# Will this change to a Trainium2 kernel pass its check?

The kernel runs 3 model parts in a row (siglip, confl, internlm) on the 8 cores of one Trainium2 chip. It is written with Tile and Bass and kept as a source tree under src/, which a build step joins into one file. The check builds it, runs it in the instruction-level simulator with the race detector on, and compares the outputs with a reference. The source before the change passes.

## The change

~~~diff
--- a/src/common/plan.py
+++ b/src/common/plan.py
@@ -44,12 +44,12 @@
     yield chain(86272, 94464, ("normS", BF, 128, 4, 288), ("normL", BF, 128, 8, 256))
     yield chain(94880, 128480, ("sw_qkv", BF, 128, 3, 9, 144), ("sw_o", BF, 128, 2, 1152), ("sw_up", BF, 128, 9, 538), ("sw_down", BF, 128, 5, 1152))
     yield chain(94464, 102656, ("v0", BF, 128, 32, 128))
-    yield chain(102656, 110848, ("iw_o", BF, 128, 2, 2048))
+    yield chain(102656, 110848, ("v1", BF, 128, 32, 128))
     yield chain(112096, 128480, ("v2", BF, 128, 32, 128), ("v3", BF, 128, 32, 128))
     yield chain(128480, 175584, ("cw_f1up", BF, 128, 8, 512), ("cw_f1down", BF, 128, 4, 1024), ("cw_qkv", BF, 128, 3, 8, 128), ("cw_o", BF, 128, 1, 1024),
                 ("cw_pw1", BF, 128, 2, 8, 128), ("cw_pw2", BF, 128, 1, 1024), ("cw_f2up", BF, 128, 8, 512), ("cw_f2down", BF, 128, 4, 1024))
     yield chain(128480, 144864, ("iw_qkv", BF, 128, 16, 512))
-    yield chain(144864, 153056, ("v1", BF, 128, 32, 128))
+    yield chain(144864, 153056, ("iw_o", BF, 128, 2, 2048))
     yield chain(175584, SLAB, ("kTc", BF, 128, 128, 128))
     yield chain(191968, 208352, ("rowT", BF, 1, 2048), ("sg_qkv", BF, 128, 3, 9, 144))
 def tables():
--- a/src/internlm/plan.py
+++ b/src/internlm/plan.py
@@ -1,8 +1,8 @@
-KEYS = 43
-W = KEYS + 7
-WO = W + 6
-KEY = (*range(KEYS, KEYS + 7), W + 7)
-VALS = (KEYS - 1, W + 9, W + 8, W + 10)
+FIRST = 43
+KEY = (*range(FIRST, FIRST + 5), FIRST + 14, FIRST + 15, FIRST + 16)
+W = FIRST + 8
+VALS = (FIRST + 5, FIRST + 6, FIRST + 7, FIRST + 17)
+WO = FIRST + 18
 KB, VB = 16, 32
 def vectors(vec, row, ins):
     for t in range(2):
--- a/src/prologue.py
+++ b/src/prologue.py
@@ -1,4 +1,5 @@
 from src.common import consts, vectors
+from src.common.exchange import ARRIVE
 from src.confl import plan as cplan
 from src.internlm import plan as iplan
 from src.siglip import entry, qkv
@@ -27,20 +28,27 @@
     nc.tensor.wait_ge(s.col_act, 1)
     vectors.columns(nc, a, vs, a["rowS"], ps, loaded, s.vec_pe, slice(18, None))
 def later(nc, a, s, stream, ins):
-    nc.sync.wait_ge(s.v_pe, 4)
+    wait = lambda sem, n: nc.sync.wait_ge(sem, ARRIVE * n)
+    wait(s.gat[0], 1)
+    iplan.keys(nc, a, stream, ins, range(2))
+    wait(s.sct[0][1], 2)
+    nc.sync.wait_ge(s.vec_pe, 3)
+    iplan.keys(nc, a, stream, ins, range(2, 5))
+    wait(s.sct[1][1], 2)
     iplan.values(nc, a, stream, ins, 0)
-    iplan.keys(nc, a, stream, ins, range(2))
-    nc.sync.wait_ge(s.vec_pe, 3)
-    nc.sync.wait_ge(s.up_pe, 1)
-    iplan.keys(nc, a, stream, ins, range(2, 7))
-    nc.sync.wait_ge(s.gat[1], 48)
+    wait(s.sct[0][1], 3)
+    iplan.values(nc, a, stream, ins, 1)
+    wait(s.sct[1][1], 3)
+    iplan.values(nc, a, stream, ins, 2)
+    wait(s.gat[1], 3)
     iplan.weights(nc, a, stream, ins)
+    iplan.keys(nc, a, stream, ins, range(5, 7))
+    wait(s.sct[1][1], 4)
+    iplan.keys(nc, a, stream, ins, range(7, 8))
+    wait(s.gat[1], 4)
+    iplan.values(nc, a, stream, ins, 3)
+    wait(s.gat[1], 6)
     iplan.last(nc, a, stream, ins)
-    iplan.keys(nc, a, stream, ins, range(7, 8))
-    iplan.values(nc, a, stream, ins, 2)
-    nc.sync.wait_ge(s.dn_pe, 40)
-    nc.sync.wait_ge(s.conv, 16)
-    iplan.values(nc, a, stream, ins, 1)
 def columns(nc, a, s, vt, vc):
     vectors.columns(nc, a, vt, a["rowT"], a.f32(4, vt.w), (s.vec_in3, 16 * len(vt.loads)), s.vec_pe)
     vectors.keep(nc, a.f32(4, vt.w), a["taps"][:, :], (s.vec_pe, 3), s.vec_dve)
--- a/src/schedule.py
+++ b/src/schedule.py
@@ -116,8 +116,7 @@
         send()
     key(7)
     warm(nc, a, 16, 0)
-def tail(nc, a, s, stream, ins, full):
-    iplan.values(nc, a, stream, ins, 3)
+def tail(nc, a, s, full):
     outputs.send(nc, s, full[2], a["y1_1"][:, :], 0, s.yout1)
     table(nc, a, ACT.Exp, 5)
     iqkv.project(nc, a, s, 6)
@@ -148,7 +147,7 @@
         prologue.first(nc, a, s, stream, ins, vs, vc, vt)
         prologue.later(nc, a, s, stream, ins)
         blocks(nc, a, s, stream, vs, vc, vt, full)
-        tail(nc, a, s, stream, ins, full)
+        tail(nc, a, s, full)
         mix.values(nc, a, s, stream)
         mix.project(nc, a, s, stream)
         mix.collect(nc, a, s)
--- a/src/siglip/plan.py
+++ b/src/siglip/plan.py
@@ -1,5 +1,5 @@
 from src.siglip.config import DH
-X0, X1, X2, X3, WQ, WK, WV, WO, UP, DOWN, DOWN_T, BO, BD, GM, BM = range(15)
+X0, X1, X2, X3, WQ, WK, WV, UP, DOWN, DOWN_T, WO, BO, BD, GM, BM = range(15)
 def vectors(vec, ins):
     g = lambda n: ins[f"siglip_{n}"]
     for n in ("b_a", "g_a"):
@@ -20,11 +20,11 @@
 def load_rest(nc, a, s, stream, ins):
     g = lambda n: ins[f"siglip_{n}"]
     put = lambda i, out, in_: stream.load(nc.sync, i, out, in_)
-    nc.sync.wait_ge(s.zero, 1)
-    put(WO, a["sw_o"][0:DH, :, :], g("w_o").rearrange("(h p) n -> p h n", p=DH))
     put(UP, a["sw_up"][:, :, :], rows(g("w_up"), 9))
     put(DOWN, a["sw_down"][:, 0:4, :], rows(g("w_down")[0:512, :], 4))
     put(DOWN_T, a["sw_down"][0:26, 4, :], g("w_down")[512:538, :])
+    nc.sync.wait_ge(s.zero, 1)
+    put(WO, a["sw_o"][0:DH, :, :], g("w_o").rearrange("(h p) n -> p h n", p=DH))
     for i, n in ((BO, "b_o"), (BD, "b_down"), (GM, "g_m"), (BM, "b_m")):
         put(i, a["brow"][:, i - BO, :], g(n).rearrange("(g w) -> g w", g=4))
 
~~~

## Review

The diff swaps the slots of v1 and iw_o in src/common/plan.py and reorders the loads in src/prologue.py. What does src/common/plan.py place at 94464 to 110848 and at 144864 to 153056, so which tiles share bytes with v0, v1 and iw_o?

~~~text
$ cat -n src/common/plan.py | sed -n '1,75p'
1	from concourse import mybir
2	BF, F = mybir.dt.bfloat16, mybir.dt.float32
3	SLAB = 208896
4	def chain(o, end, *items):
5	    out = {}
6	    for name, dtype, *shape in items:
7	        n = 4 if dtype == F else 2
8	        for s in shape[1:]:
9	            n *= s
10	        out[name] = (o, shape, dtype)
11	        o += -(-n // 32) * 32
12	    assert o <= end, (items[0][0], o, end)
13	    return out
14	def constants():
15	    yield chain(0, 2176, ("ident", BF, 128, 128), ("sel", BF, 128, 2, 32), ("gsum", F, 128, 128), ("selg", BF, 4, 128),
16	                ("perm", BF, 128, 128), ("fold", F, 128, 32), ("ident32", F, 128, 128), ("junk", F, 128, 8), ("ones", F, 128, 1))
17	    yield chain(2176, 11072, ("biasA", BF, 128, 9), ("gainA", F, 128, 9), ("colC", BF, 128, 96), ("vecS", F, 128, 64),
18	                ("vecC", F, 128, 96), ("taps", F, 128, 17), ("brow", BF, 4, 8, 288), ("qkvb", F, 128, 6), ("biasL", BF, 128, 4, 256))
19	def owner():
20	    both = lambda name, dtype, n: ((name + "0", dtype, 128, n), (name + "1", dtype, 128, n))
21	    yield chain(11072, 22528, ("xown", F, 128, 2, 288), *both("xn", BF, 288), *both("tmp", F, 288), ("normO", BF, 128, 2, 256),
22	                *both("hsend", BF, 288), ("st", F, 128, 2, 6), ("mv", F, 128, 2, 2), ("tot", F, 128, 2, 4), ("nw", F, 128, 2, 2, 4),
23	                *both("y0_", BF, 288), *both("y1_", BF, 256), ("y2", BF, 128, 256))
24	def exchange():
25	    both = lambda name, *shape: ((name + "0", BF, *shape), (name + "1", BF, *shape))
26	    yield chain(22528, 55296, *both("hall", 128, 8, 288), *both("part", 128, 2, 1152), *both("recv", 128, 2, 1152), *both("hid", 128, 5, 256))
27	    yield chain(22528, 50176, ("h1", BF, 128, 9, 512), ("xnat", BF, 128, 4, 1152), ("xn1_0", BF, 128, 1152), ("xn1_1", BF, 128, 1152),
28	                ("st1", F, 128, 4, 3, 6), ("mv1", F, 128, 4, 2), ("nx1", F, 128, 2, 2), ("nw1", F, 128, 2, 2, 2), ("x64", BF, 64, 1152))
29	    yield chain(50176, 55296, ("y2all", BF, 128, 8, 256))
30	def scratch():
31	    yield chain(55296, 67776, ("qT", BF, 128, 2, 512), ("kT", BF, 128, 2, 512), ("V", BF, 128, 4, 144), ("P", BF, 128, 3, 512),
32	                ("PT", BF, 128, 2, 512), ("mixT", BF, 128, 2, 512), ("sm", F, 128, 4, 4))
33	    yield chain(55296, 67776, ("rowS", BF, 1, 5632))
34	    yield chain(67776, 86272, ("cs", BF, 128, 2, 4, 32), ("cexp", BF, 128, 8, 128), ("cosT", BF, 128, 512), ("sinT", BF, 128, 512),
35	                ("swap", BF, 128, 128), ("diag", BF, 128, 15, 128), ("uT", BF, 128, 526), ("qraw", BF, 128, 512), ("kraw", BF, 128, 512),
36	                ("vraw", BF, 128, 2, 256), ("rt", F, 128, 2, 256), ("sig", F, 128, 2, 256), ("cst", F, 128, 4, 6), ("cmv", F, 128, 4, 2),
37	                ("csq", F, 128, 2, 4), ("ctot", F, 128, 2, 4), ("cstall", F, 128, 8, 8), ("cn", BF, 128, 4, 128))
38	    yield chain(68288, 70336, ("inverse", BF, 128, 3, 128))
39	    yield chain(77536, 86272, ("rowL", BF, 4, 10, 256))
40	    yield chain(67776, 86272, ("it1", F, 128, 256), ("it2", F, 128, 128), ("rot", F, 128, 128), ("prod", F, 128, 256), ("vT", BF, 128, 128),
41	                ("vN", BF, 128, 128), ("qI", BF, 128, 128, 2), ("sT", F, 128, 256), ("im", F, 128, 4), ("isum", F, 128, 8),
42	                ("iP", F, 128, 2, 128), ("iPb", BF, 128, 2, 128), ("idiag", BF, 128, 2, 128), ("iPT", BF, 128, 128, 2), ("mixI", BF, 128, 256))
43	def weights():
44	    yield chain(86272, 94464, ("normS", BF, 128, 4, 288), ("normL", BF, 128, 8, 256))
45	    yield chain(94880, 128480, ("sw_qkv", BF, 128, 3, 9, 144), ("sw_o", BF, 128, 2, 1152), ("sw_up", BF, 128, 9, 538), ("sw_down", BF, 128, 5, 1152))
46	    yield chain(94464, 102656, ("v0", BF, 128, 32, 128))
47	    yield chain(102656, 110848, ("iw_o", BF, 128, 2, 2048))
48	    yield chain(112096, 128480, ("v2", BF, 128, 32, 128), ("v3", BF, 128, 32, 128))
49	    yield chain(128480, 175584, ("cw_f1up", BF, 128, 8, 512), ("cw_f1down", BF, 128, 4, 1024), ("cw_qkv", BF, 128, 3, 8, 128), ("cw_o", BF, 128, 1, 1024),
50	                ("cw_pw1", BF, 128, 2, 8, 128), ("cw_pw2", BF, 128, 1, 1024), ("cw_f2up", BF, 128, 8, 512), ("cw_f2down", BF, 128, 4, 1024))
51	    yield chain(128480, 144864, ("iw_qkv", BF, 128, 16, 512))
52	    yield chain(144864, 153056, ("v1", BF, 128, 32, 128))
53	    yield chain(175584, SLAB, ("kTc", BF, 128, 128, 128))
54	    yield chain(191968, 208352, ("rowT", BF, 1, 2048), ("sg_qkv", BF, 128, 3, 9, 144))
55	def tables():
56	    for part in (constants, owner, exchange, scratch, weights):
57	        yield from part()
~~~

Placement answered: sw_o lies at 102656 to 107264 and sw_up starts at 107264, so the new v1 overlays both; the new iw_o at 144864 to 153056 overlays cw_qkv and cw_o; kTc from 191968 overlays rowT and sg_qkv. In which order does src/prologue.py, named by the diff, load tiles on nc.sync, and with which waits?

~~~text
$ cat -n src/prologue.py | sed -n '1,60p'
1	from src.common import consts, vectors
2	from src.confl import plan as cplan
3	from src.internlm import plan as iplan
4	from src.siglip import entry, qkv
5	from src.siglip import plan as splan
6	def first(nc, a, s, stream, ins, vs, vc, vt):
7	    splan.vectors(vs, ins)
8	    vectors.load(nc.scalar, vs, a["rowS"], s.vec_in)
9	    splan.load(nc, a, stream, ins)
10	    consts.make(nc, a, s)
11	    nc.sync.wait_ge(*stream.at(splan.WV))
12	    splan.load_rest(nc, a, s, stream, ins)
13	    pid = nc.sync.partition_id()
14	    cplan.load(nc, a, stream, ins, pid)
15	    cplan.vectors(vc, vt, ins, pid)
16	    iplan.vectors(vc, vt, ins)
17	    vectors.load(nc.sync, vt, a["rowT"], s.vec_in3)
18	    vectors.load_columns(nc.sync, vc, a["colC"], s.vec_in2)
19	    nc.tensor.wait_ge(s.con_dve, 1)
20	    ps, loaded = a.f32(7, vs.w), (s.vec_in, 16 * len(vs.loads))
21	    vectors.columns(nc, a, vs, a["rowS"], ps, loaded, s.vec_pe, slice(0, 18))
22	    nc.scalar.wait_ge(s.vec_pe, 1)
23	    nc.scalar.copy(a["biasA"][:, :], ps[:, 0:9])
24	    nc.scalar.copy(a["gainA"][:, :], ps[:, 9:18]).then_inc(s.col_act, 1)
25	    qkv.clear(nc, a, s)
26	    entry.residual_load(nc, a, s, ins, nc.gpsimd.partition_id())
27	    nc.tensor.wait_ge(s.col_act, 1)
28	    vectors.columns(nc, a, vs, a["rowS"], ps, loaded, s.vec_pe, slice(18, None))
29	def later(nc, a, s, stream, ins):
30	    nc.sync.wait_ge(s.v_pe, 4)
31	    iplan.values(nc, a, stream, ins, 0)
32	    iplan.keys(nc, a, stream, ins, range(2))
33	    nc.sync.wait_ge(s.vec_pe, 3)
34	    nc.sync.wait_ge(s.up_pe, 1)
35	    iplan.keys(nc, a, stream, ins, range(2, 7))
36	    nc.sync.wait_ge(s.gat[1], 48)
37	    iplan.weights(nc, a, stream, ins)
38	    iplan.last(nc, a, stream, ins)
39	    iplan.keys(nc, a, stream, ins, range(7, 8))
40	    iplan.values(nc, a, stream, ins, 2)
41	    nc.sync.wait_ge(s.dn_pe, 40)
42	    nc.sync.wait_ge(s.conv, 16)
43	    iplan.values(nc, a, stream, ins, 1)
44	def columns(nc, a, s, vt, vc):
45	    vectors.columns(nc, a, vt, a["rowT"], a.f32(4, vt.w), (s.vec_in3, 16 * len(vt.loads)), s.vec_pe)
46	    vectors.keep(nc, a.f32(4, vt.w), a["taps"][:, :], (s.vec_pe, 3), s.vec_dve)
47	    vectors.keep(nc, a["colC"][:, 0 : vc.w], a["vecC"][:, 0 : vc.w], (s.vec_in2, 16 * len(vc.loads)), s.vec_dve)
48	    for eng in (nc.scalar, nc.vector):
49	        eng.wait_ge(s.vec_dve, 3)
~~~

The diff rewrites later and tail, and src/schedule.py holds tail and blocks. What order do the engines follow there, and which loads go out after prologue.later, so that the points at which sw_o, sw_up, cw_qkv and cw_o are last read can be placed against the new waits?

~~~text
$ cat -n src/schedule.py | sed -n '1,80p'
1	from concourse import mybir
2	from src import prologue
3	from src.common import outputs, own, plan, vectors
4	from src.common.arena import Arena
5	from src.common.sems import Sems
6	from src.common.stream import Stream
7	from src.common.warm import table, warm
8	from src.confl import attn, chain, conv, ff, tables
9	from src.confl import plan as cplan
10	from src.confl import qkv as cqkv
11	from src.internlm import keys, mix, scores, spread
12	from src.internlm import plan as iplan
13	from src.internlm import qkv as iqkv
14	from src.siglip import attn as sattn
15	from src.siglip import chain as schain
16	from src.siglip import ff as sff
17	from src.siglip import start
18	ACT = mybir.ActivationFunctionType
19	BF = mybir.dt.bfloat16
20	def blocks(nc, a, s, stream, vs, vc, vt, full):
21	    S, C = (lambda n: a["vecS"][:, vs.col[n] :]), (lambda n: a["vecC"][:, vc.col[n] :])
22	    C1 = lambda n: C(n)[:, 0:1]
23	    key = lambda c: keys.chunk(nc, a, s, stream, c, (4, 7))
24	    got = lambda h, k, factor: chain.collect(nc, a, s, h, k, factor)
25	    take = lambda h: chain.handover(nc, a, s, h, 1, 288)
26	    go = lambda h, k, n: chain.settle(nc, a, s, h, k, n)
27	    out = lambda h, k: own.launch(nc, a, s, h, k, 256)
28	    def finish():
29	        vectors.keep(nc, a.f32(7, vs.w), a["vecS"][:, 0 : vs.w], (s.vec_pe, 2), s.vec_dve)
30	        for eng in (nc.scalar, nc.vector, nc.tensor):
31	            eng.wait_ge(s.vec_dve, 1)
32	    start.run(nc, a, s, stream, S("b_q"), finish)
33	    sattn.run(nc, a, s, stream)
34	    table(nc, a, ACT.Gelu_apprx_tanh, 0)
35	    schain.collect(nc, a, s, 0)
36	    schain.settle(nc, a, s, 0)
37	    own.launch(nc, a, s, 0, 0, 288)
38	    nc.tensor.wait_ge(s.at_x, 4)
39	    tables.norms(nc, a, s, stream)
40	    nc.vector.wait_ge(s.tab_act, 11)
41	    nc.tensor.wait_ge(s.tab_act, 11)
42	    prologue.columns(nc, a, s, vt, vc)
43	    schain.collect(nc, a, s, 1)
44	    up_bias = a["vecS"][:, vs.col["b_up"] : vs.col["b_up"] + 4], S("b_up_t")
45	    sff.up(nc, a, s, stream, 0, up_bias, {0: lambda: schain.settle(nc, a, s, 1), 1: lambda: own.launch(nc, a, s, 1, 0, 288)})
46	    tables.expand(nc, a, s, stream, a["taps"])
47	    cqkv.clear(nc, a, s)
48	    sff.down(nc, a, s, stream, 0, {})
49	    sff.up(nc, a, s, stream, 1, up_bias, {3: lambda: take(0), 4: lambda: go(0, 1, 0)})
50	    sff.down(nc, a, s, stream, 1, {1: lambda: out(0, 1)})
51	    table(nc, a, ACT.Silu, 1)
52	    tables.turn(nc, a, s)
53	    up1 = lambda h, hooks: ff.up(nc, a, s, stream, h, "f1", 10 + 4 * h, 2, C("b_f1up"), cplan.F1UP, hooks)
54	    down1 = lambda h, hooks: ff.down(nc, a, s, stream, h, "f1", 10 + 4 * h, (24 + 4 * h, 18 + 4 * h, 6), cplan.F1DOWN, hooks)
55	    up1(0, {2: lambda: take(1), 3: lambda: go(1, 1, 0)})
56	    down1(0, {0: lambda: out(1, 1)})
57	    nc.tensor.wait_ge(s.tab_dve, 3)
58	    key(0)
59	    up1(1, {1: lambda: got(0, 2, 0.5), 2: lambda: go(0, 2, 1), 3: lambda: own.launch(nc, a, s, 0, 2, 256, False)})
60	    down1(1, {})
61	    cqkv.project(nc, a, s, stream, 0, 3, (26, 6), C1, {1: lambda: got(1, 2, 0.5), 2: lambda: go(1, 2, 1)})
62	    out(1, 2)
63	    cqkv.rotate(nc, a, s, 0)
64	    cqkv.project(nc, a, s, stream, 1, 3, (26, 6), C1)
65	    table(nc, a, ACT.Exp, 2)
66	    cqkv.rotate(nc, a, s, 1)
67	    for h in range(2):
68	        outputs.send(nc, s, full[0], a[f"y0_{h}"][:, :], h, s.yout0)
69	    attn.run(nc, a, s, stream, 8, 4, (32, 26, 6))
70	    table(nc, a, ACT.Sigmoid, 3)
71	    for h in range(2):
72	        got(h, 3, 1.0)
73	        go(h, 3, 2)
74	        out(h, 3)
75	    key(1)
76	    nc.tensor.wait_ge(s.dn_act, 30)
77	    nc.tensor.wait_ge(s.dn_dve, 10)
78	    conv.glu(nc, a, s, stream, 0, 4, C1)
79	    key(2)
80	    conv.glu(nc, a, s, stream, 1, 4, C1)
~~~

The loads after prologue.first are those of later, on nc.sync with the old waits v_pe, vec_pe, up_pe, gat[1], dn_pe and conv, and values 3, which the source before the change issues in tail; blocks runs siglip, then confl ff, qkv, attn, conv. The diff renumbers KEY, VALS, W, WO: which indices do weights, last, keys and values in src/internlm/plan.py pass to stream.load, in which order?

~~~text
$ cat -n src/internlm/plan.py | sed -n '1,45p'
1	KEYS = 43
2	W = KEYS + 7
3	WO = W + 6
4	KEY = (*range(KEYS, KEYS + 7), W + 7)
5	VALS = (KEYS - 1, W + 9, W + 8, W + 10)
6	KB, VB = 16, 32
7	def vectors(vec, row, ins):
8	    for t in range(2):
9	        vec.add(f"ilm_g{t}", ins["internlm_g_a"][1024 * t : 1024 * t + 1024], 8)
10	    for n in ("cos", "sin"):
11	        row.add(n, ins[f"internlm_{n}"][0, :], starts=(0, 64))
12	def keys(nc, a, stream, ins, chunks):
13	    src = ins["internlm_k_past"].rearrange("b k s e -> s (b k) e")
14	    for c in chunks:
15	        stream.load(nc.sync, KEY[c], a["kTc"][:, KB * c : KB * c + KB, :], src[:, KB * c : KB * c + KB, :])
16	def values(nc, a, stream, ins, c):
17	    src = ins["internlm_v_past"].rearrange("b k s e -> s (b k) e")
18	    stream.load(nc.sync, VALS[c], a[f"v{c}"][:, :, :], src[:, VB * c : VB * c + VB, :])
19	def weights(nc, a, stream, ins):
20	    lo, i = 0, W
21	    for n in ("w_q", "w_k", "w_v"):
22	        w = ins[f"internlm_{n}"]
23	        for t in range(2):
24	            out = a["iw_qkv"][:, 8 * t : 8 * t + 8, lo : lo + w.shape[1]]
25	            stream.load(nc.sync, i, out, w[1024 * t : 1024 * t + 1024, :].rearrange("(p c) n -> p c n", c=8))
26	            i += 1
27	        lo += w.shape[1]
28	def last(nc, a, stream, ins):
29	    stream.load(nc.sync, WO, a["iw_o"][:, :, :], ins["internlm_w_o"].rearrange("(g p) n -> p g n", p=128))
~~~

New indices: keys 43 to 47, values 48, 49, 50, weights 51 to 56, keys 57, 58, 59, value 60, WO 61; the old lowest, VALS[0], was 42, so 42 is no longer used here. Does src/common/stream.py, imported by schedule.py, map indices to semaphores so that a skipped index or the changed order alters a count?

~~~text
$ cat -n src/common/stream.py | sed -n '1,50p'
1	RING = 16
2	class Stream:
3	    def __init__(self, tc):
4	        self.ring = [tc.alloc_semaphore(f"load{i}") for i in range(RING)]
5	    def at(self, i):
6	        return self.ring[i % RING], 16 * (i // RING + 1)
7	    def load(self, eng, i, out, in_):
8	        if i >= RING:
9	            eng.wait_ge(self.ring[i % RING], 16 * (i // RING))
10	        eng.dma_start(out=out, in_=in_).then_inc(self.ring[i % RING], 16)
~~~

Load i waits for ring[i % 16] at 16*(i//16), so index 58, the new KEY[6], needs indices 10, 26 and 42 to have landed, or it blocks nc.sync. prologue.py runs cplan.load before later: does src/confl/plan.py issue index 42 itself, and what are its indices, tiles and waits?

~~~text
$ cat -n src/confl/plan.py | sed -n '1,60p'
1	from concourse import bass
2	from src.confl.config import TAPS
3	(F1UP, F1DOWN, WQ, WK, WV, WO, COS, SIN, B_F1, B_O, PW1U, PW1G, PW2, B_PW2, F2UP, F2DOWN, B_F2, NORMS) = range(15, 33)
4	ROW = {"b_f1down": (B_F1, 4), "b_o": (B_O, 5), "b_pw2": (B_PW2, 6), "b_f2down": (B_F2, 7)}
5	NORM = ("f1", "a", "c", "f2", "out")
6	def vectors(vec, row, ins, pid):
7	    g = lambda n: ins[f"confl_{n}"]
8	    for n in ("b_f1up", "b_f2up"):
9	        vec.add(n, g(n), 4)
10	    for n in ("b_q", "b_k", "b_v", "g_dw", "b_dw"):
11	        vec.add(n, g(n))
12	    for i, n in enumerate(("b_u", "b_gate")):
13	        vec.add(n, g("b_pw1")[bass.ds(pid * 128 + 1024 * i, 128)])
14	    row.add("taps", g("taps").rearrange("j c -> (j c)"), 1, TAPS)
15	def rows(w, k):
16	    return w.rearrange("(p c) n -> p c n", c=k)
17	def load(nc, a, stream, ins, pid):
18	    g = lambda n: ins[f"confl_{n}"]
19	    put = lambda i, out, in_: stream.load(nc.sync, i, out, in_)
20	    row = lambda n: put(ROW[n][0], a["brow"][:, ROW[n][1], 0:256], g(n).rearrange("(g w) -> g w", g=4))
21	    put(F1UP, a["cw_f1up"][:, :, :], rows(g("w_f1up"), 8))
22	    put(F1DOWN, a["cw_f1down"][:, :, :], rows(g("w_f1down"), 4))
23	    for i, n in enumerate("qkv"):
24	        put(WQ + i, a["cw_qkv"][:, i, :, :], rows(g(f"w_{n}"), 8))
25	    put(WO, a["cw_o"][:, :, :], rows(g("w_o"), 1))
26	    for i, n in enumerate(("cos", "sin")):
27	        put(COS + i, a["cs"][:, i, :, :], g(n).rearrange("(p t) e -> p t e", t=4))
28	    row("b_f1down")
29	    row("b_o")
30	    for i in range(2):
31	        put(PW1U + i, a["cw_pw1"][:, i, :, :], rows(g("w_pw1"), 8)[:, :, bass.ds(pid * 128 + 1024 * i, 128)])
32	    put(PW2, a["cw_pw2"][:, :, :], rows(g("w_pw2"), 1))
33	    row("b_pw2")
34	    put(F2UP, a["cw_f2up"][:, :, :], rows(g("w_f2up"), 8))
35	    put(F2DOWN, a["cw_f2down"][:, :, :], rows(g("w_f2down"), 4))
36	    row("b_f2down")
37	    for i, n in enumerate(NORM):
38	        for j in range(2):
39	            put(NORMS + 2 * i + j, a["rowL"][:, 2 * i + j, :], g(("g_", "b_")[j] + n).rearrange("(g w) -> g w", g=4))
~~~

Confl's load issues 15 to 31 and NORMS 32 to 41, so not 42. Old VALS[0] = 43 - 1 = 42 was the source of ring[10]'s third step; KEY[6] = 58 still waits for 48 there. Does any other place in src issue a stream load, touch the ring, or wait by an index such as 42?

~~~text
$ grep -rnE 'stream\.load\(|\.ring|alloc_semaphore|stream\.at|put = |Stream\(|RING|iplan\.[A-Z]' src
src/prologue.py:11:    nc.sync.wait_ge(*stream.at(splan.WV))
src/schedule.py:142:    s, stream = Sems(tc), Stream(tc)
src/internlm/mix.py:14:            t.wait_ge(*stream.at(plan.VALS[part]))
src/internlm/mix.py:21:    t.wait_ge(*stream.at(plan.WO))
src/internlm/plan.py:15:        stream.load(nc.sync, KEY[c], a["kTc"][:, KB * c : KB * c + KB, :], src[:, KB * c : KB * c + KB, :])
src/internlm/plan.py:18:    stream.load(nc.sync, VALS[c], a[f"v{c}"][:, :, :], src[:, VB * c : VB * c + VB, :])
src/internlm/plan.py:25:            stream.load(nc.sync, i, out, w[1024 * t : 1024 * t + 1024, :].rearrange("(p c) n -> p c n", c=8))
src/internlm/plan.py:29:    stream.load(nc.sync, WO, a["iw_o"][:, :, :], ins["internlm_w_o"].rearrange("(g p) n -> p g n", p=128))
src/internlm/qkv.py:12:        v.wait_ge(*stream.at(plan.W + 2 * i + t))
src/internlm/keys.py:5:    t.wait_ge(*stream.at(plan.KEY[c]))
src/common/stream.py:1:RING = 16
src/common/stream.py:4:        self.ring = [tc.alloc_semaphore(f"load{i}") for i in range(RING)]
src/common/stream.py:6:        return self.ring[i % RING], 16 * (i // RING + 1)
src/common/stream.py:8:        if i >= RING:
src/common/stream.py:9:            eng.wait_ge(self.ring[i % RING], 16 * (i // RING))
src/common/stream.py:10:        eng.dma_start(out=out, in_=in_).then_inc(self.ring[i % RING], 16)
src/common/sems.py:13:            setattr(self, n, tc.alloc_semaphore(n))
src/common/sems.py:15:            setattr(self, n, [tc.alloc_semaphore(f"{n}{h}") for h in range(2)])
src/common/sems.py:17:            setattr(self, n, tc.alloc_semaphore(n, fresh=True))
src/confl/ff.py:7:    mlp.up(nc, a, s, h, n, K, lambda c, m: cols[:, c, m, :], FF, ACT.Silu, lambda m: bias[:, m : m + 1], arrived, stream.at(load), hooks)
src/confl/ff.py:11:    mlp.down(nc, a, s, h, pieces, D, lhs, FF, a[f"cw_{f}down"], ready, stream.at(load), False, hooks, later=later)
src/confl/tables.py:9:        v.wait_ge(*stream.at(plan.COS + i))
src/confl/tables.py:34:    loaded = [stream.at(plan.NORMS + i) for i in range(10)] + [stream.at(i) for i, _ in plan.ROW.values()]
src/confl/attn.py:17:    mlp.down(nc, a, s, h, pieces, D, lhs, [128], a["cw_o"], [(s.at_x, outs + 2 * h + 2)], stream.at(plan.WO), True, {})
src/confl/plan.py:19:    put = lambda i, out, in_: stream.load(nc.sync, i, out, in_)
src/confl/conv.py:16:        t.wait_ge(*stream.at(plan.PW1U + i))
src/confl/conv.py:65:    mlp.down(nc, a, s, h, pieces, D, lhs, [128], a["cw_pw2"], [(s.cv_act, h + 1)], stream.at(plan.PW2), True, hooks)
src/confl/qkv.py:14:        t.wait_ge(*stream.at(plan.WQ + i))
src/siglip/ff.py:9:    mlp.up(nc, a, s, h, 5 * h, K, w, FF, ACT.Gelu_apprx_tanh, lambda m: bias[0][:, m : m + 1] if m < 4 else bias[1][:, 0:1], 1, stream.at(plan.UP), hooks)
src/siglip/ff.py:13:    nc.tensor.wait_ge(*stream.at(plan.DOWN_T))
src/siglip/ff.py:14:    mlp.down(nc, a, s, h, (12 + 6 * h, 6 + 6 * h, 6), D, lhs, FF, a["sw_down"], ready, stream.at(plan.DOWN), False, hooks)
src/siglip/start.py:5:            entry.statistics(nc, a, 2 * pair + j, stream.at(plan.X0 + 2 * pair + j))
src/siglip/attn.py:19:    loaded = [stream.at(i) for i in (plan.BO, plan.BD, plan.GM, plan.BM)]
src/siglip/attn.py:29:    mlp.down(nc, a, s, h, (6 * h, 3 * h, 3 * h), D, lhs, [128, 128], a["sw_o"], ready, stream.at(plan.WO), True, {})
src/siglip/plan.py:17:        stream.load(nc.sync, X0 + t, a["xnat"][:, t, :], x[:, t, :])
src/siglip/plan.py:19:        stream.load(nc.sync, WQ + i, a["sw_qkv"][:, i, :, :], rows(g(n), 9))
src/siglip/plan.py:22:    put = lambda i, out, in_: stream.load(nc.sync, i, out, in_)
src/siglip/qkv.py:16:        t.wait_ge(*stream.at(plan.WQ + i))
src/siglip/qkv.py:24:    nc.vector.wait_ge(*stream.at(plan.WQ + i))
src/siglip/qkv.py:29:    nc.scalar.wait_ge(*stream.at(plan.WK))
~~~

The list shows stream.load in siglip/plan.py, confl/plan.py and internlm/plan.py, and the ring touched in stream.py; the printed load calls hold no 42 in the changed numbering. Open from the diff: who increments sct, gat and zero, and who uses sw_down, sw_o, sw_up, so that a race ahead of KEY[6] can be judged?

~~~text
$ grep -rnE 's\.zero|\bsct\b|\bgat\b|ARRIVE|"sw_(o|up|down)"|sg_qkv|\.load = |\bring\b' src
src/prologue.py:36:    nc.sync.wait_ge(s.gat[1], 48)
src/schedule.py:114:    nc.gpsimd.wait_ge(s.gat[1], 96)
src/internlm/mix.py:2:from src.common.exchange import ARRIVE
src/internlm/mix.py:34:    sem, rounds = ((s.sct[1][0], 7), (s.sct[1][1], 7), (s.conv, 2), (s.free, 2))[n]
src/internlm/mix.py:35:    return sem, ARRIVE * rounds
src/internlm/spread.py:29:    exchange.gather(nc, s, a["hall1"][:, :, 0:256], a["hsend1"][:, 0:256], s.gat[1])
src/internlm/qkv.py:3:from src.common.exchange import ARRIVE
src/internlm/qkv.py:25:    t.wait_ge(s.gat[1], ARRIVE * arrived)
src/common/stream.py:4:        self.ring = [tc.alloc_semaphore(f"load{i}") for i in range(RING)]
src/common/stream.py:6:        return self.ring[i % RING], 16 * (i // RING + 1)
src/common/stream.py:9:            eng.wait_ge(self.ring[i % RING], 16 * (i // RING))
src/common/stream.py:10:        eng.dma_start(out=out, in_=in_).then_inc(self.ring[i % RING], 16)
src/common/mlp.py:3:from src.common.exchange import ARRIVE
src/common/mlp.py:7:    t.wait_ge(s.gat[h], ARRIVE * arrived)
src/common/mlp.py:48:    exchange.scatter(nc, s, a[f"recv{h}"][:, u : u + 1, 0:D], a[f"part{h}"][:, u : u + 1, 0:D], s.sct[h][u])
src/common/plan.py:45:    yield chain(94880, 128480, ("sw_qkv", BF, 128, 3, 9, 144), ("sw_o", BF, 128, 2, 1152), ("sw_up", BF, 128, 9, 538), ("sw_down", BF, 128, 5, 1152))
src/common/plan.py:54:    yield chain(191968, 208352, ("rowT", BF, 1, 2048), ("sg_qkv", BF, 128, 3, 9, 144))
src/common/own.py:3:from src.common.exchange import ARRIVE
src/common/own.py:11:        t.wait_ge(s.sct[h][u], ARRIVE * (k + 1))
src/common/own.py:52:    exchange.gather(nc, s, a[f"hall{h}"][:, :, 0:W], a[f"hsend{h}"][:, 0:W], s.gat[h])
src/common/own.py:54:        nc.gpsimd.wait_ge(s.gat[h], ARRIVE * (k + 1))
src/common/exchange.py:1:ARRIVE = 16
src/common/exchange.py:8:    assert i.ins.remote_sem_inc() == ARRIVE, i.ins.remote_sem_inc()
src/common/sems.py:18:        self.gat, self.sct = (self.gat0, self.gat1), ((self.sct00, self.sct01), (self.sct10, self.sct11))
src/confl/conv.py:3:from src.common.exchange import ARRIVE
src/confl/conv.py:14:    t.wait_ge(s.gat[h], ARRIVE * arrived)
src/confl/conv.py:45:    v.wait_ge(s.conv, ARRIVE)
src/confl/qkv.py:3:from src.common.exchange import ARRIVE
src/confl/qkv.py:12:    t.wait_ge(s.gat[h], ARRIVE * arrived)
src/siglip/ff.py:7:    cols = a["sw_up"][:, :, 0:512].rearrange("p c (q m) -> p c m q", m=4)
src/siglip/ff.py:8:    w = lambda c, m: cols[:, c, m, :] if m < 4 else a["sw_up"][:, c, 512:538]
src/siglip/ff.py:14:    mlp.down(nc, a, s, h, (12 + 6 * h, 6 + 6 * h, 6), D, lhs, FF, a["sw_down"], ready, stream.at(plan.DOWN), False, hooks)
src/siglip/attn.py:15:    nc.gpsimd.wait_ge(s.free, exchange.ARRIVE)
src/siglip/attn.py:29:    mlp.down(nc, a, s, h, (6 * h, 3 * h, 3 * h), D, lhs, [128, 128], a["sw_o"], ready, stream.at(plan.WO), True, {})
src/siglip/plan.py:23:    nc.sync.wait_ge(s.zero, 1)
src/siglip/plan.py:24:    put(WO, a["sw_o"][0:DH, :, :], g("w_o").rearrange("(h p) n -> p h n", p=DH))
src/siglip/plan.py:25:    put(UP, a["sw_up"][:, :, :], rows(g("w_up"), 9))
src/siglip/plan.py:26:    put(DOWN, a["sw_down"][:, 0:4, :], rows(g("w_down")[0:512, :], 4))
src/siglip/plan.py:27:    put(DOWN_T, a["sw_down"][0:26, 4, :], g("w_down")[512:538, :])
src/siglip/qkv.py:9:    for n in ("sw_o", "qT", "kT", "mixT"):
(46 lines in all)
~~~

own.py line 11 and mlp.py line 48 handle sct and own.py line 52 handles gat, in multiples of ARRIVE = 16; siglip/qkv.py line 9 names sw_o for clearing. What in src/siglip/qkv.py sets zero, and who reads sg_qkv or sw_qkv there, so that the earlier UP and DOWN loads and keys 5 and 6 can be judged?

~~~text
$ cat -n src/siglip/qkv.py | sed -n '1,60p'
1	from concourse import mybir
2	from src.siglip import plan
3	from src.siglip.config import DH, HEADS, K, QKV, SCALE
4	ALU = mybir.AluOpType
5	ACT = mybir.ActivationFunctionType
6	BANKS = (4, 7, 5, 6)
7	def clear(nc, a, s):
8	    nc.gpsimd.wait_ge(s.vec_pe, 2)
9	    for n in ("sw_o", "qT", "kT", "mixT"):
10	        x = nc.gpsimd.memset(a[n][64:128, :, :], 0.0)
11	    x.then_inc(s.zero, 1)
12	def fold(nc, a, s, stream):
13	    t, w, ps, bias = nc.tensor, a["sw_qkv"], a.f32(0, 6), a["biasA"]
14	    t.wait_ge(s.col_act, 1)
15	    for i in range(3):
16	        t.wait_ge(*stream.at(plan.WQ + i))
17	        for hd in range(HEADS):
18	            out = ps[0:DH, 2 * i + hd : 2 * i + hd + 1]
19	            for c in range(K):
20	                x = t.matmul(out, w[:, i, c, hd * DH : hd * DH + DH], bias[:, c : c + 1], start=c == 0, stop=c == K - 1, skip_group_check=True)
21	    x.then_inc(s.fold_pe, 1)
22	def scale(nc, a, s, stream, i):
23	    nc.vector.wait_ge(s.col_act, 1)
24	    nc.vector.wait_ge(*stream.at(plan.WQ + i))
25	    gain = a["gainA"][:, :].unsqueeze(2).broadcast_to([128, K, QKV])
26	    nc.vector.tensor_tensor(a["sg_qkv"][:, i, :, :], a["sw_qkv"][:, i, :, :], gain, ALU.mult).then_inc(s.fold_w, 1)
27	def scale_k(nc, a, s, stream):
28	    nc.scalar.wait_ge(s.col_act, 1)
29	    nc.scalar.wait_ge(*stream.at(plan.WK))
30	    for c in range(K):
31	        x = nc.scalar.activation(a["sg_qkv"][:, 1, c, :], a["sw_qkv"][:, 1, c, :], ACT.Copy, scale=a["gainA"][:, c : c + 1])
32	    x.then_inc(s.fold_k, 1)
33	def biases(nc, a, s, rows):
34	    nc.vector.wait_ge(s.fold_pe, 1)
35	    nc.vector.tensor_tensor(a["qkvb"][0:DH, :], a.f32(0, 6)[0:DH, :], rows[0:DH, 0:6], ALU.add).then_inc(s.fold_dve, 1)
36	def keys(nc, a, s, h):
37	    t, h1, w = nc.tensor, a["h1"], a["sg_qkv"]
38	    t.wait_ge(s.n1_act, 2 * h + 2)
39	    t.wait_ge(s.n1_evd, 2 * h + 2)
40	    for g in range(4):
41	        i, hd = g // 2, g % 2
42	        t.wait_ge(*((s.fold_w, 1), (s.fold_k, 1))[i])
43	        ps = a.f32(BANKS[g])[0:DH, h * 256 : h * 256 + 256]
44	        for c in range(K):
45	            x = t.matmul(ps, w[:, i, c, hd * DH : hd * DH + DH], h1[:, c, h * 256 : h * 256 + 256], start=c == 0, stop=c == K - 1, skip_group_check=True)
46	        x.then_inc(s.qk_pe, 1)
47	def keep(nc, a, s):
48	    nc.vector.wait_ge(s.fold_dve, 1)
49	    for eng in (nc.vector, nc.scalar, nc.tensor):
50	        eng.wait_ge(s.zero, 1)
51	    for g in range(4):
52	        i, hd = g // 2, g % 2
53	        ps, b = a.f32(BANKS[g])[0:DH, :], a["qkvb"][0:DH, g : g + 1]
54	        if i:
55	            nc.scalar.wait_ge(s.fold_dve, 1)
56	            nc.scalar.wait_ge(s.qk_pe, 5 + g)
57	            nc.scalar.activation(a["kT"][0:DH, hd, :], ps, ACT.Identity, bias=b).then_inc(s.qk_act, 1)
58	        else:
59	            nc.vector.wait_ge(s.qk_pe, 5 + g)
60	            nc.vector.tensor_scalar(a["qT"][0:DH, hd, :], ps, b, SCALE, ALU.add, ALU.mult).then_inc(s.qk_dve, 1)
~~~

qkv.py line 10 clears sw_o rows 64 to 128 among sw_o, qT, kT and mixT, so the earlier UP and DOWN loads miss that memset; sg_qkv feeds matmuls at lines 37 to 45. In schedule.py past line 80, which engine waits stand behind KEY[6] and the later loads, and does anything else feed ring[10]?

~~~text
$ cat -n src/schedule.py | sed -n '80,156p'
80	    conv.glu(nc, a, s, stream, 1, 4, C1)
81	    table(nc, a, ACT.Silu, 4)
82	    nc.tensor.wait_ge(s.kt_act, 6)
83	    conv.taps(nc, a, s)
84	    iqkv.angles(nc, a)
85	    for c in (3, 4):
86	        keys.chunk(nc, a, s, stream, c, (2, 3))
87	    conv.norm(nc, a, s, C1)
88	    nc.tensor.wait_ge(s.kt_act, 10)
89	    for j, h in enumerate((1, 0)):
90	        conv.project(nc, a, s, stream, h, (40 + 4 * j, 30 + 2 * j, 10 + 2 * j), {})
91	    nc.tensor.wait_ge(s.cv_dve, 4)
92	    for h in (1, 0):
93	        got(h, 4, 1.0)
94	        go(h, 4, 3)
95	        out(h, 4)
96	        key(6 - h)
97	    up2 = lambda j, h, hooks: ff.up(nc, a, s, stream, h, "f2", 18 + 4 * j, 5, C("b_f2up"), cplan.F2UP, hooks)
98	    down2 = lambda j, h, hooks, later=None: ff.down(nc, a, s, stream, h, "f2", 18 + 4 * j, (48 + 4 * j, 34 + 4 * j, 14), cplan.F2DOWN, hooks, later)
99	    for t in range(2):
100	        iqkv.fold(nc, a, s, stream, C(f"ilm_g{t}"), t)
101	    up2(0, 1, {})
102	    down2(0, 1, {})
103	    up2(1, 0, {3: lambda: got(1, 5, 0.5)})
104	    def last_norm():
105	        own.average(nc, a, s, 1, 5)
106	        chain.final(nc, a, s, 1, 5)
107	        spread.square(nc, a, s)
108	    def last_spread():
109	        spread.average(nc, a, s, 11)
110	        spread.normalize(nc, a, s)
111	    rest = []
112	    down2(1, 0, {0: last_norm, 2: last_spread}, rest)
113	    spread.launch(nc, a, s)
114	    nc.gpsimd.wait_ge(s.gat[1], 96)
115	    for send in rest:
116	        send()
117	    key(7)
118	    warm(nc, a, 16, 0)
119	def tail(nc, a, s, stream, ins, full):
120	    iplan.values(nc, a, stream, ins, 3)
121	    outputs.send(nc, s, full[2], a["y1_1"][:, :], 0, s.yout1)
122	    table(nc, a, ACT.Exp, 5)
123	    iqkv.project(nc, a, s, 6)
124	    iqkv.rotate(nc, a, s)
125	    scores.cached(nc, a, s, lambda: own.total(nc, a, s, 0, 5, 256))
126	    scores.softmax(nc, a, s, lambda: own.update(nc, a, s, 0, 5, 256, 0.5))
127	    nc.sync.wait_ge(s.yout0, 16 * 8)
128	    nc.sync.wait_ge(s.il_pe, 8)
129	    nc.sync.nop().then_inc(s.fin, 1)
130	    nc.scalar.wait_ge(s.yout1, 16 * 4)
131	    nc.scalar.nop().then_inc(s.fin1, 1)
132	    own.average(nc, a, s, 0, 5)
133	    chain.final(nc, a, s, 0, 5)
134	    nc.gpsimd.wait_ge(s.y_dve, 4)
135	    outputs.send(nc, s, full[1], a["y1_0"][:, :], 0, s.yout2)
136	def run(tc, ins, outs):
137	    nc = tc.nc
138	    ins = {n: t[(slice(None),) * len(t.shape)] for n, t in ins.items()}
139	    a = Arena(nc, plan.SLAB)
140	    for table in plan.tables():
141	        a.place(table)
142	    s, stream = Sems(tc), Stream(tc)
143	    vs, vc, vt = vectors.Vectors(), vectors.Columns(), vectors.Vectors()
144	    rows = (outs[0], outs[1][0:256, :], outs[1][256:512, :])
145	    full = [nc.dram_tensor(f"full{i}", list(o.shape), BF) for i, o in enumerate(rows)]
146	    done = {(s.fin, 1): [full[0][:, :]], (s.fin1, 1): [full[2][:, :]], (s.fin3, 1): [full[1][:, :]], (s.fin2, 1): a.listed(None, range(8))}
147	    with tc.tile_critical(name="layers", done=done):
148	        prologue.first(nc, a, s, stream, ins, vs, vc, vt)
149	        prologue.later(nc, a, s, stream, ins)
150	        blocks(nc, a, s, stream, vs, vc, vt, full)
151	        tail(nc, a, s, stream, ins, full)
152	        mix.values(nc, a, s, stream)
153	        mix.project(nc, a, s, stream)
154	        mix.collect(nc, a, s)
155	        outputs.send_blocks(nc, s, a["y2all"][:, :, :], a["y2"][:, :], s.last)
156	        nc.scalar.wait_ge(s.yout2, 16 * 4)
~~~

schedule.py line 96 runs key(5) then key(6), and line 117 key(7); those lines feed no ring semaphore. Before the KEY[6] load, v0, v1 and v2 each go out after a wait on an sct count, besides the earlier waits for gat[0] and vec_pe and the ring wait of each load: in src/common/mlp.py, do the scatters for unit u follow the matmuls that read the overlaid weights, sw_o, sw_up and sw_down?

~~~text
$ cat -n src/common/mlp.py | sed -n '1,60p'
1	from concourse import mybir
2	from src.common import exchange, tokens
3	from src.common.exchange import ARRIVE
4	ACT = mybir.ActivationFunctionType
5	def up(nc, a, s, h, n, K, w, sizes, func, bias, arrived, loaded, hooks):
6	    t, hall, hid = nc.tensor, a[f"hall{h}"], a[f"hid{h}"]
7	    t.wait_ge(s.gat[h], ARRIVE * arrived)
8	    t.wait_ge(*loaded)
9	    for m, rows in enumerate(sizes):
10	        ps = a.f32((n + m) % 2, 256)
11	        if n + m > 1:
12	            t.wait_ge(s.up_act, n + m - 1)
13	        for c in range(K):
14	            i = t.matmul(ps[0:rows, :], w(c, m), tokens.half(hall, c), start=c == 0, stop=c == K - 1)
15	        i.then_inc(s.up_pe, 1)
16	        nc.scalar.wait_ge(s.up_pe, n + m + 1)
17	        nc.scalar.activation(hid[0:rows, m, :], ps[0:rows, :], func, bias=bias(m)[0:rows, 0:1]).then_inc(s.up_act, 1)
18	        hooks.get(m, lambda: None)()
19	def pieces(D):
20	    return [(u, lo, min(512, D - lo)) for u in range(2) for lo in range(0, D, 512)]
21	def down(nc, a, s, h, n, D, lhs, sizes, w, ready, loaded, both, hooks, later=None):
22	    t, part, count = nc.tensor, a[f"part{h}"], len(pieces(D)) // 2
23	    t.wait_ge(*loaded)
24	    t.wait_ge(s.dn_act, n[1])
25	    t.wait_ge(s.dn_dve, n[2])
26	    for q, (u, lo, cols) in enumerate(pieces(D)):
27	        ps, dve = a.f32(2 + q % 2, cols), both and q % 2
28	        if q > 1:
29	            t.wait_ge(*((s.dn_dve, n[2] + q // 2) if dve else (s.dn_act, n[1] + (q // 2 if both else q - 1))))
30	        for m, rows in enumerate(sizes):
31	            if q == 0 or (u == 1 and lo == 0):
32	                t.wait_ge(*ready[m] if q == 0 else ready[-1])
33	            i = t.matmul(ps, lhs(m, u), w[0:rows, m, lo : lo + cols], start=m == 0, stop=m == len(sizes) - 1)
34	        i.then_inc(s.dn_pe, 1)
35	        eng = nc.vector if dve else nc.scalar
36	        eng.wait_ge(s.dn_pe, n[0] + q + 1)
37	        out = part[:, u, lo : lo + cols]
38	        (eng.tensor_copy(out, ps) if dve else eng.copy(out, ps)).then_inc(s.dn_dve if dve else s.dn_act, 1)
39	        hooks.get(q, lambda: None)()
40	        if q % count == count - 1:
41	            u and hooks.get("last", lambda: None)()
42	            copies = n[1] + (q // 2 if both else q) + 1, n[2] + ((q + 1) // 2 if both else 0)
43	            send = lambda u=u, copies=copies: scatter(nc, a, s, h, u, D, copies)
44	            send() if later is None else later.append(send)
45	def scatter(nc, a, s, h, u, D, copies):
46	    nc.gpsimd.wait_ge(s.dn_act, copies[0])
47	    nc.gpsimd.wait_ge(s.dn_dve, copies[1])
48	    exchange.scatter(nc, s, a[f"recv{h}"][:, u : u + 1, 0:D], a[f"part{h}"][:, u : u + 1, 0:D], s.sct[h][u])
~~~

The deciding point is ring[10], which needs three increments of 16 ahead of index 58. Which dma_start, then_inc or other load calls in src might step a ring semaphore besides stream.py line 10, and does a clear or preset of a semaphore exist?

~~~text
$ grep -rnE 'dma_start|\.load\(|sem_clear|sem_inc|stream\.[a-z]+\(.*[0-9]{2}|then_inc\(\*|NORMS' src
src/prologue.py:8:    vectors.load(nc.scalar, vs, a["rowS"], s.vec_in)
src/prologue.py:9:    splan.load(nc, a, stream, ins)
src/prologue.py:14:    cplan.load(nc, a, stream, ins, pid)
src/prologue.py:17:    vectors.load(nc.sync, vt, a["rowT"], s.vec_in3)
src/schedule.py:163:    nc.sync.dma_start(out=outs[2][:, :], in_=a["y2all"][:, :, :].rearrange("p q w -> p (q w)"))
src/internlm/plan.py:15:        stream.load(nc.sync, KEY[c], a["kTc"][:, KB * c : KB * c + KB, :], src[:, KB * c : KB * c + KB, :])
src/internlm/plan.py:18:    stream.load(nc.sync, VALS[c], a[f"v{c}"][:, :, :], src[:, VB * c : VB * c + VB, :])
src/internlm/plan.py:25:            stream.load(nc.sync, i, out, w[1024 * t : 1024 * t + 1024, :].rearrange("(p c) n -> p c n", c=8))
src/internlm/plan.py:29:    stream.load(nc.sync, WO, a["iw_o"][:, :, :], ins["internlm_w_o"].rearrange("(g p) n -> p g n", p=128))
src/common/outputs.py:12:    eng.dma_start(out=view(out), in_=view(full))
src/common/stream.py:10:        eng.dma_start(out=out, in_=in_).then_inc(self.ring[i % RING], 16)
src/common/vectors.py:23:        eng.dma_start(out=tile[:, lo : lo + k], in_=ap.rearrange("(p k) -> p k", k=k)).then_inc(sem, 16)
src/common/vectors.py:26:        eng.dma_start(out=row[:, lo : lo + n], in_=ap.rearrange("(r n) -> r n", r=1)).then_inc(sem, 16)
src/common/exchange.py:8:    assert i.ins.remote_sem_inc() == ARRIVE, i.ins.remote_sem_inc()
src/confl/tables.py:34:    loaded = [stream.at(plan.NORMS + i) for i in range(10)] + [stream.at(i) for i, _ in plan.ROW.values()]
src/confl/plan.py:3:(F1UP, F1DOWN, WQ, WK, WV, WO, COS, SIN, B_F1, B_O, PW1U, PW1G, PW2, B_PW2, F2UP, F2DOWN, B_F2, NORMS) = range(15, 33)
src/confl/plan.py:19:    put = lambda i, out, in_: stream.load(nc.sync, i, out, in_)
src/confl/plan.py:39:            put(NORMS + 2 * i + j, a["rowL"][:, 2 * i + j, :], g(("g_", "b_")[j] + n).rearrange("(g w) -> g w", g=4))
src/siglip/plan.py:17:        stream.load(nc.sync, X0 + t, a["xnat"][:, t, :], x[:, t, :])
src/siglip/plan.py:19:        stream.load(nc.sync, WQ + i, a["sw_qkv"][:, i, :, :], rows(g(n), 9))
src/siglip/plan.py:22:    put = lambda i, out, in_: stream.load(nc.sync, i, out, in_)
src/siglip/entry.py:43:        nc.gpsimd.dma_start(out=a["x64"][16 * t : 16 * t + 16, :], in_=ins["siglip_x"][bass.ds(pid * 16 + 128 * t, 16), :]).then_inc(s.res_in, 16)
~~~

The grep showed the ring stepped at stream.py line 10; other matched increments go to sem or res_in, and no semaphore clear appeared. So ring[10] gets indices 10 and 26, that is 32, while index 58 needs 48. mlp.py lines 34 to 48 put each scatter after its matmuls. Does the changed kernel stop on this wait?

## Verdict

1. The change renumbers the InternLM loads, swaps v1 and iw_o, and moves loads to sct and gat waits.
2. Numbering: stream.py line 9 makes load i wait for ring[i % 16] at 16*(i//16). KEY[6] = 43 + 15 = 58 needs ring[10] at 48, from indices 10, 26 and 42. Index 10 is siglip WO, 26 is PW1G. Formerly 42 was VALS[0] = 43 - 1. Now InternLM starts at 43, siglip ends at 14, and confl ends at NORMS + 9 = 41 (confl/plan.py lines 3 and 37 to 39). The ring is stepped at stream.py line 10, so ring[10] stays at 32.
3. nc.sync blocks at KEY[6]; key(6) at schedule.py line 96 needs ring[10] at 64 (keys.py line 5), so the tensor engine blocks too.
4. siglip order: clear touches sw_o, qT, kT, mixT (qkv.py line 9); WO still waits for zero. Closed.
5. kTc: chunk 4 starts at 175584 + 4*4096 = 191968, on rowT, behind vec_pe 3; chunk 2 and 3 lie below. Likely safe; the body of vectors.columns was not read.
6. v1 and v2 over sw_o, sw_up, sw_down: mlp.py sends a scatter after its matmuls are copied, and sct[0][1] round 3 belongs to f1, later on the tensor engine. Likely safe; the remote count was not read in full, so v0 over sw_qkv and chunk 5 over sg_qkv stay open.
7. The new iw_o over cw_qkv and cw_o stays behind KEY[6], never reached. Step 2 weighs most: deadlock.

Forecast: deadlock.

## The check

~~~text
tile_stack_siglip_confl_internlm.py: 41 modules, 1428 lines
E   concourse.bass_interp.DeadlockException: Deadlock detected!
Core 5 deadlocked waiting for Sem194 (load10), sem=32 is_ge 48 in I-412
Core 5 deadlocked waiting for Sem155 (kt_pe), sem=12 is_ge 13 in I-2915
Core 5 deadlocked waiting for Sem194 (load10), sem=32 is_ge 64 in I-2905
Core 5 deadlocked waiting for Sem169 (own_pe1), sem=10 is_ge 11 in I-3098
Core 5 deadlocked waiting for Sem105 (dn_act), sem=34 is_ge 36 in I-3016
(cores stuck: [0, 1, 2, 3, 4, 5, 6, 7]; every core's waits and its program are in check.log)
1 failed
~~~

## Finding the cause

check.log text names load10 at 32 against 48 in I-412, which is the KEY[6] load of index 58, and the tensor engine behind it at 64. The cause is the missing 42. If the numbering is closed, nc.sync waits for gat[1] at 6 rounds: which other code queues on nc.sync behind later and could block?

~~~text
$ grep -rnE 'nc\.sync|eng = |def send|outputs\.send' src
src/prologue.py:12:    nc.sync.wait_ge(*stream.at(splan.WV))
src/prologue.py:14:    pid = nc.sync.partition_id()
src/prologue.py:18:    vectors.load(nc.sync, vt, a["rowT"], s.vec_in3)
src/prologue.py:19:    vectors.load_columns(nc.sync, vc, a["colC"], s.vec_in2)
src/prologue.py:31:    wait = lambda sem, n: nc.sync.wait_ge(sem, ARRIVE * n)
src/prologue.py:35:    nc.sync.wait_ge(s.vec_pe, 3)
src/schedule.py:68:        outputs.send(nc, s, full[0], a[f"y0_{h}"][:, :], h, s.yout0)
src/schedule.py:120:    outputs.send(nc, s, full[2], a["y1_1"][:, :], 0, s.yout1)
src/schedule.py:126:    nc.sync.wait_ge(s.yout0, 16 * 8)
src/schedule.py:127:    nc.sync.wait_ge(s.il_pe, 8)
src/schedule.py:128:    nc.sync.nop().then_inc(s.fin, 1)
src/schedule.py:134:    outputs.send(nc, s, full[1], a["y1_0"][:, :], 0, s.yout2)
src/schedule.py:154:        outputs.send_blocks(nc, s, a["y2all"][:, :, :], a["y2"][:, :], s.last)
src/schedule.py:161:        outputs.store(nc.sync, rows[i], full[i])
src/schedule.py:162:    nc.sync.dma_start(out=outs[2][:, :], in_=a["y2all"][:, :, :].rearrange("p q w -> p (q w)"))
src/internlm/plan.py:15:        stream.load(nc.sync, KEY[c], a["kTc"][:, KB * c : KB * c + KB, :], src[:, KB * c : KB * c + KB, :])
src/internlm/plan.py:18:    stream.load(nc.sync, VALS[c], a[f"v{c}"][:, :, :], src[:, VB * c : VB * c + VB, :])
src/internlm/plan.py:25:            stream.load(nc.sync, i, out, w[1024 * t : 1024 * t + 1024, :].rearrange("(p c) n -> p c n", c=8))
src/internlm/plan.py:29:    stream.load(nc.sync, WO, a["iw_o"][:, :, :], ins["internlm_w_o"].rearrange("(g p) n -> p g n", p=128))
src/common/outputs.py:1:def send(nc, s, full, src, h, sem):
src/common/outputs.py:7:def send_blocks(nc, s, every, src, sem):
src/common/mlp.py:35:        eng = nc.vector if dve else nc.scalar
src/confl/plan.py:19:    put = lambda i, out, in_: stream.load(nc.sync, i, out, in_)
src/siglip/plan.py:17:        stream.load(nc.sync, X0 + t, a["xnat"][:, t, :], x[:, t, :])
src/siglip/plan.py:19:        stream.load(nc.sync, WQ + i, a["sw_qkv"][:, i, :, :], rows(g(n), 9))
src/siglip/plan.py:22:    put = lambda i, out, in_: stream.load(nc.sync, i, out, in_)
src/siglip/plan.py:26:    nc.sync.wait_ge(s.zero, 1)
~~~

Of the exchanges behind the new waits, the sct scatters are sent at mlp.py line 48; the earlier grep pointed to own.py at line 11, a wait for sct, and line 52, a gather on gat, and to spread.py line 29, a gather on gat[1]. In which order do sct rounds and gat rounds k step there, and does each wait in later count the round that lies behind the last reader of the overlaid bytes?

~~~text
$ cat -n src/common/own.py | sed -n '1,60p'
1	from concourse import mybir
2	from src.common import exchange
3	from src.common.exchange import ARRIVE
4	from src.common.rsqrt import rsqrt
5	ALU = mybir.AluOpType
6	BANK = 5
7	def total(nc, a, s, h, k, W):
8	    t, ps, recv, sel = nc.tensor, a.f32(BANK + h, W), a[f"recv{h}"], a["sel"]
9	    t.wait_ge(s.own_dve[h], 2 * k)
10	    for u in range(2):
11	        t.wait_ge(s.sct[h][u], ARRIVE * (k + 1))
12	        for g in range(4):
13	            i = t.matmul(ps[32 * g : 32 * g + 32, :], sel[:, u, :], recv[:, u, g * W : g * W + W], start=u == 0, stop=u == 1, skip_group_check=True)
14	    i.then_inc(s.own_pe[h], 1)
15	def prepare(nc, a, h, bias, factor=1.0):
16	    x = a["xown"][:, h, 0 : bias.shape[1]]
17	    nc.vector.scalar_tensor_tensor(x, bias, factor, x, ALU.mult, ALU.add)
18	def update(nc, a, s, h, k, W, factor=1.0):
19	    v, x = nc.vector, a["xown"][:, h, 0:W]
20	    v.drain()
21	    v.wait_ge(s.own_pe[h], 2 * k + 1)
22	    v.scalar_tensor_tensor(x, a.f32(BANK + h, W), factor, x, ALU.mult, ALU.add)
23	    v.drain()
24	    rows(nc, a, s, h, W)
25	def rows(nc, a, s, h, W):
26	    v, st, mv = nc.vector, a["st"][:, h, :], a["mv"][:, h, :]
27	    v.bn_stats(st, a["xown"][:, h, 0:W])
28	    v.drain()
29	    v.bn_aggr(mv, st)
30	    v.drain()
31	    v.scalar_tensor_tensor(mv[:, 1:2], mv[:, 0:1], mv[:, 0:1], mv[:, 1:2], ALU.mult, ALU.add).then_inc(s.own_dve[h], 1)
32	def average(nc, a, s, h, k):
33	    nc.tensor.wait_ge(s.own_dve[h], 2 * k + 1)
34	    nc.tensor.matmul(a.f32(BANK + h, 2), a["gsum"][:, :], a["mv"][:, h, :], start=True, stop=True).then_inc(s.own_pe[h], 1)
35	def moments(nc, a, s, h, k, eps):
36	    v, ps, tot = nc.vector, a.f32(BANK + h, 2), a["tot"][:, h, :]
37	    v.wait_ge(s.own_pe[h], 2 * k + 2)
38	    v.tensor_scalar(tot[:, 1:2], ps[:, 1:2], eps, None, ALU.add)
39	    v.drain()
40	    v.scalar_tensor_tensor(tot[:, 2:3], ps[:, 0:1], ps[:, 0:1], tot[:, 1:2], ALU.mult, ALU.subtract)
41	    return ps[:, 0:1], rsqrt(v, tot[:, 2:3], a["nw"][:, h, :, 0:1])
42	def normalize(nc, a, s, h, k, W, eps, gain, bias):
43	    v, xn, tmp, K = nc.vector, a[f"xn{h}"][:, 0:W], a[f"tmp{h}"][:, 0:W], W // 32
44	    mean, r = moments(nc, a, s, h, k, eps)
45	    v.scalar_tensor_tensor(tmp, a["xown"][:, h, 0:W], mean, gain, ALU.subtract, ALU.mult)
46	    v.drain()
47	    v.scalar_tensor_tensor(xn, tmp, r, bias, ALU.mult, ALU.add)
48	    v.drain()
49	    v.transpose(a[f"hsend{h}"][:, 0:W].rearrange("p (c t) -> p c t", c=K), xn.rearrange("p (q c) -> p c q", c=K)).then_inc(s.own_dve[h], 1)
50	def launch(nc, a, s, h, k, W, hold=True):
51	    nc.gpsimd.wait_ge(s.own_dve[h], 2 * k + 2)
52	    exchange.gather(nc, s, a[f"hall{h}"][:, :, 0:W], a[f"hsend{h}"][:, 0:W], s.gat[h])
53	    if hold:
54	        nc.gpsimd.wait_ge(s.gat[h], ARRIVE * (k + 1))
~~~

The earlier grep showed ARRIVE = 16 at line 1 of src/common/exchange.py and an assert at line 8 on the remote increments. Does one scatter or gather step a receiver's semaphore by 16 in total or by 16 for each sender?

~~~text
$ cat -n src/common/exchange.py | sed -n '1,30p'
1	ARRIVE = 16
2	def gather(nc, s, out, src, sem):
3	    return nc.gpsimd.remote_dma_broadcast_einops(out, src, remote_sem=sem, local_sem=s.sent, repeat="R p f -> S p R f")
4	def scatter(nc, s, out, src, sem):
5	    return nc.gpsimd.remote_dma_broadcast_einops(out, src, remote_sem=sem, local_sem=s.sent, rearrange="R (S i) u f -> S (R i) u f")
6	def credit(nc, s, sem, *bufs):
7	    i = nc.gpsimd.remote_sem_update_broadcast(sem, s.sent, release=list(bufs))
8	    assert i.ins.remote_sem_inc() == ARRIVE, i.ins.remote_sem_inc()
~~~

own.py line 54 waits for gat[h] at ARRIVE * (k + 1), and exchange.py showed ARRIVE = 16 without the per-sender share in full. The nc.sync list shows schedule.py lines 126 to 128, 161 and 162 on nc.sync, queued behind later. Does closing the index gap let nc.sync pass KEY[6] and the check finish?

The message names load10 at 32 against 48 in I-412, on nc.sync. stream.py line 9 makes load 58 wait for ring[58 % 16] = ring[10] at 16*(58//16) = 48. That count comes from indices 10 (siglip WO), 26 (PW1G) and 42. The diff set FIRST = 43 in src/internlm/plan.py and gave 43 to KEY[0], while the old numbering gave 42 to VALS[0] as KEYS - 1. The confl loads end at NORMS + 9 = 41, so 42 is loaded by nobody and ring[10] stays at 32. KEY[6] = FIRST + 15 = 58 therefore blocks nc.sync, and the tensor engine at key(6) waits for load10 at 64 in I-2905. The other stuck waits likely follow from it.

~~~diff
--- a/src/internlm/plan.py
+++ b/src/internlm/plan.py
@@ -1,4 +1,4 @@
-FIRST = 43
+FIRST = 42
 KEY = (*range(FIRST, FIRST + 5), FIRST + 14, FIRST + 15, FIRST + 16)
 W = FIRST + 8
 VALS = (FIRST + 5, FIRST + 6, FIRST + 7, FIRST + 17)
~~~

The indices then run from 42 to 60 without a gap, in the order in which later issues them, so ring[10] reaches 48 before index 58. The deadlock should go and the check should likely pass, with the swapped slots and new waits kept.

~~~text
tile_stack_siglip_confl_internlm.py: 41 modules, 1428 lines
Relative error of output 0 in the simulator: 3.649e-03
Relative error of output 1 in the simulator: 4.975e-03
Relative error of output 2 in the simulator: 6.490e-03
1 passed
~~~

## Why

In src/common/stream.py a load with index i of 16 or more first waits until ring[i % 16] reaches 16*(i//16), and each load adds 16. The change set FIRST = 43 in src/internlm/plan.py, while the confl loads end at NORMS + 9 = 41, so no load had index 42, formerly VALS[0]. KEY[6], index 58, needs ring[10] at 48, but indices 10 and 26 bring it only to 32. The failing run shows load10 at 32 against 48, and a second wait on it for 64. Setting FIRST = 42 was the sole edit before the passing run; the swapped slots and new waits stayed, so the gap is isolated as the cause.

Here the kernel held where the InternLM indices followed confl's 41 without a gap, and deadlocked where index 42 was skipped and a later load waited for its count.

Read before the verdict: src/common/plan.py:1-75, src/prologue.py:1-60, src/schedule.py:1-80, src/internlm/plan.py:1-45, src/common/stream.py:1-50, src/confl/plan.py:1-60, src/siglip/qkv.py:1-60, src/schedule.py:80-156, src/common/mlp.py:1-60.
